# Will this change to a Trainium2 kernel pass its check?

The kernel runs 3 model parts in a row (aimv2, helium, llama1b) on the 8 cores of one Trainium2 chip. It is written with Tile and Bass and kept as a source tree under src/, which a build step joins into one file. The check builds it, runs it in the instruction-level simulator with the race detector on, and compares the outputs with a reference. The source before the change passes.

## The change

~~~diff
--- a/src/common/stream.py
+++ b/src/common/stream.py
@@ -1,5 +1,5 @@
-RING = 12
-WINDOW = 4
+RING = 8
+WINDOW = 3
 class Stream:
     def __init__(self, tc):
         self.tc, self.nc = tc, tc.nc
--- a/src/helium/loads.py
+++ b/src/helium/loads.py
@@ -6,12 +6,12 @@
     w, first = ((b.wqkv, 0), (b.wtwin, 1024))[half]
     for c, n, name in ((0, HEADS * P, "helium_w_q"), (HEADS * P, P, "helium_w_k"), (HEADS * P + P, P, "helium_w_v")):
         src = ins[name][first : first + 1024, :].rearrange("(k p) c -> p k c", p=P)
-        loads += pieces(w, w[:, :, c : c + n], src, 1024 // n)
+        loads.append((w, w[:, :, c : c + n], src))
     if half:
         for raw, name in ((b.cosn, "helium_cos"), (b.sinn, "helium_sin")):
             loads.append((raw, raw[:], ins[name][:, :].rearrange("(t p) c -> p t c", p=P)))
     k.stream.load("load_helium", loads, after=after)
 def load_back(k, b, after):
     src = k.ins["helium_w_o"][:, :].rearrange("(k p) c -> p k c", p=P)
-    k.stream.load("load_helium_o", pieces(b.wo, b.wo[:], src, 4), after=after)
+    k.stream.load("load_helium_o", pieces(b.wo, b.wo[:], src, 8), after=after)
 
--- a/src/llama1b/loads.py
+++ b/src/llama1b/loads.py
@@ -4,17 +4,17 @@
 def load_cache(k, c, which, after):
     tensor, name = {"k": (c.kc, "llama1b_k_past"), "v": (c.vc, "llama1b_v_past")}[which]
     src = k.ins[name][:, 0, :, :].rearrange("b (p t) e -> p b t e", p=P)
-    k.stream.load("load_cache", pieces(tensor, tensor[:], src, 4), after=after)
+    k.stream.load("load_cache", pieces(tensor, tensor[:], src, 8), after=after)
 def load_front(k, c, after):
     ins, loads = k.ins, []
     for first, n, name in ((0, HEADS * HEAD, "q"), (HEADS * HEAD, HEAD, "k"), ((HEADS + 1) * HEAD, HEAD, "v")):
         src = ins[f"llama1b_w_{name}"][:, :].rearrange("(k p) c -> p k c", p=P)
         for w, tiles in ((c.wqkv[0], slice(0, FIRST)), (c.wqkv[1], slice(FIRST, KT))):
-            loads += pieces(w, w[:, :, first : first + n], src[:, tiles, :], 1280 // n)
+            loads.append((w, w[:, :, first : first + n], src[:, tiles, :]))
     for raw, name in ((c.cosn, "cos"), (c.sinn, "sin")):
         loads.append((raw, raw[:], ins[f"llama1b_{name}"][0:1, :].to_broadcast([SEQS, 32])))
     k.stream.load("load_llama1b", loads, after=after)
 def load_back(k, c, after):
     src = k.ins["llama1b_w_o"][:, :].rearrange("(k p) c -> p k c", p=P)
-    k.stream.load("load_llama1b_o", pieces(c.wo, c.wo[:], src, 4), after=after)
+    k.stream.load("load_llama1b_o", pieces(c.wo, c.wo[:], src, 8), after=after)
 
~~~

## Review

The diff lowers RING from 12 to 8 and WINDOW from 4 to 3 in src/common/stream.py, and changes how loads are split into pieces. This first listing asks which lines of src/ use RING, WINDOW, pieces or the stream's load method.

~~~text
$ grep -rnE 'RING|WINDOW|pieces\(|stream\b' src
src/aimv2/loads.py:13:    k.stream.load("load_gains", first, queue="scalar")
src/aimv2/loads.py:14:    k.stream.load("load_entry", rows + projections)
src/aimv2/loads.py:20:    k.stream.load("load_mlp", [
src/common/core.py:4:from src.common.stream import Stream
src/common/core.py:12:        self.stream = Stream(tc)
src/common/stream.py:1:RING = 12
src/common/stream.py:2:WINDOW = 4
src/common/stream.py:6:        self.ring = [tc.alloc_semaphore(f"load{i}") for i in range(RING)]
src/common/stream.py:7:        self.total = [0] * RING
src/common/stream.py:10:        done, count, engine, window = {}, {}, getattr(self.nc, queue), WINDOW if after else 0
src/common/stream.py:14:                done[self.ring[self.next % RING], 16] = [t[:] for t in after]
src/common/stream.py:15:            listed = {(self.next + j) % RING for j in range(len(loads))}
src/common/stream.py:17:                i, behind = self.next % RING, (self.next - window) % RING
src/common/stream.py:25:def pieces(tensor, dst, src, step):
src/llama1b/loads.py:1:from src.common.stream import pieces
src/llama1b/loads.py:7:    k.stream.load("load_cache", pieces(tensor, tensor[:], src, 4), after=after)
src/llama1b/loads.py:13:            loads += pieces(w, w[:, :, first : first + n], src[:, tiles, :], 1280 // n)
src/llama1b/loads.py:16:    k.stream.load("load_llama1b", loads, after=after)
src/llama1b/loads.py:19:    k.stream.load("load_llama1b_o", pieces(c.wo, c.wo[:], src, 4), after=after)
src/helium/loads.py:1:from src.common.stream import pieces
src/helium/loads.py:9:        loads += pieces(w, w[:, :, c : c + n], src, 1024 // n)
src/helium/loads.py:13:    k.stream.load("load_helium", loads, after=after)
src/helium/loads.py:16:    k.stream.load("load_helium_o", pieces(b.wo, b.wo[:], src, 4), after=after)
~~~

The listing shows RING and WINDOW used in src/common/stream.py at lines 1 to 17, and load called from src/aimv2/loads.py, src/helium/loads.py and src/llama1b/loads.py. This read asks how a load picks its semaphore, what it waits for, and how pieces cuts a transfer.

~~~text
$ cat -n src/common/stream.py | sed -n '1,45p'
1	RING = 12
2	WINDOW = 4
3	class Stream:
4	    def __init__(self, tc):
5	        self.tc, self.nc = tc, tc.nc
6	        self.ring = [tc.alloc_semaphore(f"load{i}") for i in range(RING)]
7	        self.total = [0] * RING
8	        self.next = 0
9	    def load(self, name, loads, queue="sync", after=()):
10	        done, count, engine, window = {}, {}, getattr(self.nc, queue), WINDOW if after else 0
11	        with self.tc.tile_critical(name=name, done=done):
12	            if after:
13	                engine.keepalive_nop([engine.lower_ap(t[:]) for t in after])
14	                done[self.ring[self.next % RING], 16] = [t[:] for t in after]
15	            listed = {(self.next + j) % RING for j in range(len(loads))}
16	            for tensor, dst, src in loads:
17	                i, behind = self.next % RING, (self.next - window) % RING
18	                if window:
19	                    engine.wait_ge(self.ring[behind], count.get(behind, 0 if behind in listed else self.total[behind]))
20	                self.next += 1
21	                count[i] = count.get(i, 0) + 16
22	                self.total[i] += 16
23	                engine.dma_start(dst, src).then_inc(self.ring[i], 16)
24	                done.setdefault((self.ring[i], count[i]), []).append(tensor[:])
25	def pieces(tensor, dst, src, step):
26	    n = dst.shape[1]
27	    return [(tensor, dst[:, i : min(i + step, n)], src[:, i : min(i + step, n)]) for i in range(0, n, step)]
~~~

src/common/stream.py lines 10 to 24 show slot i as next modulo RING, a wait on the slot WINDOW places behind only when after is given, and window 0 otherwise. Hazard one: a load without a window that lists more than 8 transfers reuses a slot unguarded. How many transfers does each call in src/aimv2/loads.py list, and which pass after?

~~~text
$ cat -n src/aimv2/loads.py | sed -n '1,40p'
1	from src.aimv2.config import TILES
2	from src.common import gains
3	from src.common.types import P, ds
4	def load_entry(k, p):
5	    ins, x = k.ins, k.ins["aimv2_x"]
6	    rows = [(p.x[t], p.x[t][:], x[t * P : (t + 1) * P, :]) for t in range(TILES)]
7	    first = gains.loads(k, k.gains.first, gains.FIRST)
8	    projections = []
9	    for part, w in enumerate((p.w1a, p.w1b)):
10	        for i, name in enumerate(("aimv2_w_q", "aimv2_w_k", "aimv2_w_v")):
11	            src = ins[name][part * 512 : part * 512 + 512, :].rearrange("(k p) c -> p k c", p=P)
12	            projections.append((w, w[:, :, i, :], src))
13	    k.stream.load("load_gains", first, queue="scalar")
14	    k.stream.load("load_entry", rows + projections)
15	def load_rest(k, p):
16	    ins = k.ins
17	    own = ins["aimv2_x"][:, ds(k.pid * P, P)].rearrange("(t p) c -> p t c", p=P)
18	    k.nc.gpsimd.dma_start(p.xs[:], own)
19	    down = ins["aimv2_w_down"]
20	    k.stream.load("load_mlp", [
21	        (p.wo, p.wo[:], ins["aimv2_w_o"][:, :].rearrange("(k p) c -> p k c", p=P)),
22	        (p.wg, p.wg[:], ins["aimv2_w_gate"][:, :].rearrange("(k p) c -> p k c", p=P)),
23	        (p.wu, p.wu[:], ins["aimv2_w_up"][:, :].rearrange("(k p) c -> p k c", p=P)),
24	        (p.wd, p.wd[:, 0:2, :], down[0 : 2 * P, :].rearrange("(k p) c -> p k c", p=P)),
25	        (p.wd, p.wd[0:96, 2, :], down[2 * P :, :]),
26	        *gains.loads(k, k.gains.second, gains.SECOND),
27	    ])
~~~

The lines show rows, six projections and five load_mlp entries without after in src/aimv2/loads.py, plus gains lists, so slots could repeat past 8; by the diff, helium now lists three transfers, plus two if half is set. Which values do TILES and the gains lists have?

~~~text
$ grep -rnE '^(TILES|HEADS|FIRST|SECOND|KT|SEQS|HEAD|P|[A-Z_, ]+) *=' src
src/main.py:2:EIGHT = ("core_a", "core_b", "hbm")
src/aimv2/config.py:1:TOKENS, WIDTH, HEAD, HIDDEN = 512, 1024, 128, 352
src/aimv2/config.py:2:TILES = TOKENS // 128
src/aimv2/config.py:3:ORDER = (1, 2, 3, 0)
src/aimv2/config.py:4:KT = WIDTH // 128
src/aimv2/config.py:5:EPS = 1e-05
src/aimv2/config.py:6:SCALE = 0.088388348
src/aimv2/config.py:7:GAIN_A, GAIN_M = 0, 8
src/aimv2/config.py:8:HID = ((0, 128), (128, 128), (256, 96))
src/aimv2/config.py:9:STAT = 0
src/aimv2/plan.py:5:ENTRY = {
src/aimv2/plan.py:10:SQUARES = per(TILES, "sq", [P, KT, P], BF16)
src/aimv2/plan.py:11:WEIGHTS = {
src/aimv2/plan.py:19:SOFTMAX = {**per(TILES, "P", [P, TOKENS], BF16), **per(TILES, "PT", [P, TILES, P], BF16)}
src/aimv2/plan.py:20:HEADS = {
src/aimv2/plan.py:25:ROWS = {
src/aimv2/plan.py:30:WORK = {
src/aimv2/plan.py:46:DOWN = {**per(TILES, "dns", [P, KT, P], BF16), **per(TILES, "hidT", [P, 3, P], BF16)}
src/aimv2/plan.py:47:RECEIVE = {
src/aimv2/fold.py:4:BANK = (4, 2, 2, 2)
src/aimv2/attention.py:5:TURN = (4, 7)
src/aimv2/attention.py:6:MIX = (5, 6)
src/aimv2/mlp_down.py:4:BANKS = (2, 3)
src/aimv2/mlp_up.py:5:GATE, UP = (6, 4, 6, 4), (7, 5, 7, 5)
src/aimv2/mlp_up.py:6:TURN = (0, 1)
src/aimv2/qkv.py:3:Q, K, V = 4, 5, 6
src/common/arena.py:2:SLAB = 206 * 1024
src/common/arena.py:3:BANKS = 8
src/common/arena.py:4:K = 1024
src/common/arena.py:5:ENTRY, ENTRY_KEYS, ENTRY_END = 0, 16 * K, 24 * K
src/common/arena.py:15:CONSTS, CONSTS_END = 132 * K, 136 * K
src/common/arena.py:16:RECEIVE, RECEIVE_END = 136 * K, 206 * K
src/common/gains.py:3:FIRST = (("aimv2_g_a", 8), ("aimv2_g_m", 8))
src/common/gains.py:4:SECOND = (("helium_g_a", 16), ("llama1b_g_a", 16))
src/common/stream.py:1:RING = 12
src/common/stream.py:2:WINDOW = 4
src/common/consts.py:3:NEG = -(2.0**100)
src/common/consts.py:4:STAT = (2.0**-8, 2.0**-10, 2.0**-11)
src/common/consts.py:5:PLACES = {
src/common/exchange.py:6:NODE = 128
(100 lines in all)
~~~

FIRST and SECOND each have two inputs, TILES is 512 over 128, so load_entry lists 4 plus 6 = 10 transfers without a window: with RING 8 two slots repeat in one section. The order of the stream's slots depends on the order of the calls. Where in src/ are load_entry, load_rest, load_front, load_back and load_cache called, and with which after?

~~~text
$ grep -rnE 'load_entry|load_rest|load_front|load_back|load_cache' src
src/aimv2/loads.py:4:def load_entry(k, p):
src/aimv2/loads.py:14:    k.stream.load("load_entry", rows + projections)
src/aimv2/loads.py:15:def load_rest(k, p):
src/schedule.py:47:        (a_loads.load_entry, a),
src/schedule.py:57:        (a_loads.load_rest, a),
src/schedule.py:58:        (h_loads.load_front, b, 0, []),
src/schedule.py:81:        (sq, a, t1, k.dve), (h_loads.load_front, b, 1, [a.sq[1]]), (h_loads.load_back, b, [a.sq[1]]),
src/schedule.py:102:        *front(0)[:1], (l_loads.load_cache, c, "k", [b.sq[0]]), (l_loads.load_front, c, [b.sq[0]]), (l_loads.load_cache, c, "v", [b.sq[0]]),
src/schedule.py:109:        (l_enter.gain, c), (l_loads.load_back, c, [c.xg]), (l_qkv.products, c, 0), (l_enter.sums, c), (l_enter.roots, c), (l_qkv.products, c, 1),
src/llama1b/loads.py:4:def load_cache(k, c, which, after):
src/llama1b/loads.py:7:    k.stream.load("load_cache", pieces(tensor, tensor[:], src, 4), after=after)
src/llama1b/loads.py:8:def load_front(k, c, after):
src/llama1b/loads.py:17:def load_back(k, c, after):
src/helium/loads.py:4:def load_front(k, b, half, after):
src/helium/loads.py:14:def load_back(k, b, after):
~~~

The schedule lines show load_entry, load_rest and the first load_front without after tiles, so without a window. The lists passed by src/aimv2/loads.py lines 7 and 26 come from gains. How many entries does gains.loads return for FIRST and SECOND?

~~~text
$ cat -n src/common/gains.py | sed -n '1,50p'
1	from src.common.arena import wide
2	from src.common.types import BF16, P
3	FIRST = (("aimv2_g_a", 8), ("aimv2_g_m", 8))
4	SECOND = (("helium_g_a", 16), ("llama1b_g_a", 16))
5	class Gains:
6	    def __init__(self, arena_, at, end):
7	        self.first, at = arena_.place("gain_rows1", [16, P], BF16, at, end)
8	        self.second, self.end = arena_.place("gain_rows2", [32, P], BF16, at, end)
9	def loads(k, raw, inputs):
10	    out, row = [], 0
11	    for name, n in inputs:
12	        out.append((raw, raw[row : row + n, :], k.ins[name][:].rearrange("(k p) -> k p", p=P)))
13	        row += n
14	    return out
15	def turn(k, number, which):
16	    nc, bank, columns = k.nc, k.bank[number], getattr(k.consts, f"gains{which}")
17	    raw = (k.gains.first, k.gains.second)[which - 1]
18	    rows = raw.shape[0]
19	    k.take(k.pe, number)
20	    n = k.pe.add(nc.tensor.transpose(wide(bank)[:, 0:rows], raw[:], k.consts.ident[0:rows, 0:rows]))
21	    k.pe.over(raw)
22	    k.dve.wait(n)
23	    k.give(k.dve.add(nc.vector.tensor_copy(columns[:], wide(bank)[:, 0:rows])), number, f"gains{which}")
24	    k.dve.over(bank)
~~~

The done map in src/common/stream.py is handed to tile_critical, and the meaning of its counts decides the semaphore hazards. Do the pages in docs/ state whether two transfers on one semaphore can be partly complete together?

~~~text
$ grep -rnE '[Ss]emaphore race|race detector|then_inc|done=' docs
(library or docs, not printed)
~~~

The grep over docs/ pointed to docs/trainium-docs/programming-models/02-tile.md lines 118 to 143 and to 05-dma-engines.md line 145. What does the Tile page say about the base of done counts and about reused semaphores?

~~~text
$ cat -n docs/trainium-docs/programming-models/02-tile.md | sed -n '116,185p'
(library or docs, not printed)
~~~

For sections with done=, 02-tile.md says that listed values are relative to the entry, that this core's increment of a listed semaphore is held until the count of the section before is full, and that the kernel orders the instructions of a body among themselves. What does 05-dma-engines.md from line 145 say about an increment of 16 and several transfers on one semaphore?

~~~text
$ cat -n docs/trainium-docs/engines/05-dma-engines.md | sed -n '127,156p'
(library or docs, not printed)
~~~

05-dma-engines.md lines 145 to 152 say two transfers in flight on one semaphore may meet a wait early. Under RING 8, load_entry places x[0] and the k part of w1b on slot 2, and x[1] and its v part on slot 3. Which lines in src/aimv2 read or hold x, w1a and w1b?

~~~text
$ grep -rnE '\bp\.(x|w1a|w1b)\b|a\.(x|w1a|w1b)\b|"w1[ab]"|per\(TILES, "x"' src
src/aimv2/norm.py:8:        inst = norms.square_rows(nc, p.h[t][:], mean, p.x[t][:], WIDTH)
src/aimv2/norm.py:10:        inst = norms.square_rows_with_eps(nc, p.h[t][:], mean, p.x[t][:], WIDTH, EPS)
src/aimv2/norm.py:12:    lane.over(p.x[t], p.h[t], p.ssq[i])
src/aimv2/norm.py:27:        p.at["scaled", t] = k.dve.add(norms.scale_rows(k.nc, k.nc.vector, p.h[t][:], p.x[t][:], r))
src/aimv2/norm.py:28:        k.dve.over(p.x[t], p.h[t], p.r[first // 2])
src/aimv2/plan.py:6:    **per(TILES, "x", [P, KT * P], BF16),
src/aimv2/plan.py:12:    "w1a": ([P, KT // 2, 3, P], BF16),
src/aimv2/plan.py:13:    "w1b": ([P, KT // 2, 3, P], BF16),
src/aimv2/loads.py:6:    rows = [(p.x[t], p.x[t][:], x[t * P : (t + 1) * P, :]) for t in range(TILES)]
src/aimv2/loads.py:9:    for part, w in enumerate((p.w1a, p.w1b)):
src/aimv2/qkv.py:6:        tensor = (p.w1a, p.w1b)[i // 4]
src/aimv2/qkv.py:18:        w = (p.w1a, p.w1b)[i // 4][:, i % 4, :, :]
src/aimv2/qkv.py:27:    pe.over(p.w1a, p.w1b, p.hT, q, kk, v)
~~~

src/aimv2/norm.py lines 8 to 10 read x, and src/aimv2/qkv.py reads w1b. Apart from slots, the diff widens the transfers, to whole weight parts and to eight entries of the second axis. Which values do HEADS, FIRST, KT and SEQS have in llama1b?

~~~text
$ grep -rnE 'HEADS|KT|FIRST|SEQS|PAST|wo"|kc"|wqkv|wtwin' src/llama1b
src/llama1b/mix.py:3:from src.llama1b.config import HEAD, HEADS, PAST, ROWS, SEQS, TILES
src/llama1b/mix.py:11:    own = wide(bank)[0:SEQS, TILES * ROWS : (TILES + 1) * ROWS]
src/llama1b/mix.py:14:    n = pe.add(nc.tensor.transpose(own, c.weights[:, PAST:], ident[0:ROWS, 0:ROWS]))
src/llama1b/mix.py:26:    for b in range(SEQS):
src/llama1b/mix.py:27:        cols = slice(b * HEADS, (b + 1) * HEADS)
src/llama1b/mix.py:29:            last = b == SEQS - 1 and t == TILES - 1
src/llama1b/mix.py:42:        rhs = c.mixT[:].rearrange("e (b h s) -> e s h b", b=SEQS, s=2)[:, s, :, :]
src/llama1b/mix.py:43:        inst = nc.tensor.matmul(bank[:, 0 : 2 * SEQS], matrix, rhs, start=s == 0, stop=s == 1)
src/llama1b/mix.py:47:    k.give(act.add(nc.scalar.copy(c.mixs[:], bank[:, 0 : 2 * SEQS].rearrange("p (h b) -> p h b", h=2))), BANK)
src/llama1b/config.py:1:SEQS, WIDTH, HEAD, HEADS, PAST = 16, 2048, 64, 4, 512
src/llama1b/config.py:2:KT = 16
src/llama1b/config.py:3:FIRST = 10
src/llama1b/config.py:4:TILES = PAST // 128
src/llama1b/config.py:5:PAIRS = SEQS // 2
src/llama1b/config.py:6:COLUMNS = (HEADS + 2) * HEAD
src/llama1b/config.py:7:ROWS = SEQS * HEADS
src/llama1b/project.py:2:from src.llama1b.config import KT, OUT, SEQS
src/llama1b/project.py:5:    nc, out = k.nc, k.bank[BANK][0:SEQS, 0:OUT]
src/llama1b/project.py:7:    matmul.accumulate(nc, out, [(c.mixR[:, i // 2, i % 2, :], c.wo[:, i, :]) for i in range(KT)], stop=False)
src/llama1b/plan.py:4:from src.llama1b.config import COLUMNS, FIRST, HEAD, HEADS, KT, OUT, PAIRS, PAST, ROWS, SEQS, TILES
src/llama1b/plan.py:6:    "kc": ([P, SEQS, TILES, HEAD], BF16),
src/llama1b/plan.py:7:    "vc": ([P, SEQS, TILES, HEAD], BF16),
src/llama1b/plan.py:8:    "keysT": ([P, PAIRS, PAST], BF16),
src/llama1b/plan.py:10:FRONT_A = {"wqkv0": ([P, FIRST, COLUMNS], BF16)}
src/llama1b/plan.py:11:FRONT_B = {"wqkv1": ([P, KT - FIRST, COLUMNS], BF16)}
src/llama1b/plan.py:12:BACK = {"wo": ([P, KT, OUT], BF16)}
src/llama1b/plan.py:13:EARLY = {"cosn": ([SEQS, 32], BF16), "sinn": ([SEQS, 32], BF16), "xs": ([P, 2, SEQS], BF16)}
src/llama1b/plan.py:15:    "cosf": ([SEQS, 2, 32], F32),
src/llama1b/plan.py:16:    "sinf": ([SEQS, 2, 32], F32),
src/llama1b/plan.py:17:    "sq": ([P, KT, SEQS], BF16),
src/llama1b/plan.py:18:    "xg": ([P, KT, SEQS], BF16),
src/llama1b/plan.py:19:    "raw": ([SEQS, COLUMNS], F32),
src/llama1b/plan.py:20:    "turnA": ([SEQS, HEADS + 1, HEAD], F32),
src/llama1b/plan.py:21:    "turnB": ([SEQS, HEADS + 1, HEAD], F32),
src/llama1b/plan.py:22:    "turned": ([SEQS, HEADS + 1, HEAD], BF16),
src/llama1b/plan.py:24:    "knew": ([P, SEQS], BF16),
src/llama1b/plan.py:25:    "vnew": ([SEQS, HEAD], BF16),
src/llama1b/plan.py:26:    "weights": ([ROWS, PAST + SEQS], BF16),
src/llama1b/plan.py:28:    "ownT": ([SEQS, ROWS], BF16),
src/llama1b/plan.py:30:    "mixs": ([P, 2, SEQS], BF16),
(80 lines in all)
~~~

The helium config and plan give the sizes of the transfers left whole by the diff. Which values stand there for HEADS, wqkv, wtwin and wo?

~~~text
$ grep -rnE 'HEADS|wqkv|wtwin|"wo"|KT' src/helium
src/helium/norm.py:3:from src.helium.config import EPS, KT, SCALE, STAT, z_tile
src/helium/norm.py:15:    n = k.pe.add(matmul.accumulate(k.nc, bank[:, 0:1], [(b.sq[t % 2][:, j, :], column) for j in range(KT)]))
src/helium/config.py:1:TOKENS, HEAD, HEADS = 384, 128, 2
src/helium/config.py:3:KT = 8
src/helium/config.py:5:OUT_KT = 16
src/helium/project.py:3:from src.helium.config import HEADS, OUT, OUT_KT
src/helium/project.py:13:    matmul.accumulate(nc, out, [(b.mixR[t][:, i // HEADS, i % HEADS, :], b.wo[:, i, :]) for i in range(OUT_KT)], stop=False)
src/helium/plan.py:4:from src.helium.config import COLUMNS, HEADS, KT, OUT, OUT_KT, TILES
src/helium/plan.py:6:    "wqkv": ([P, KT, COLUMNS], BF16),
src/helium/plan.py:7:    "wtwin": ([P, KT, COLUMNS], BF16),
src/helium/plan.py:8:    "wo": ([P, OUT_KT, OUT], BF16),
src/helium/plan.py:15:    "qkT": ([P, HEADS + 1, TILES * P], BF16),
src/helium/plan.py:21:    **per(TILES, "mixs", [P, HEADS, P], BF16),
src/helium/plan.py:25:    **per(TILES * HEADS, "nmax", [P, 1], F32),
src/helium/plan.py:26:    **per(TILES * HEADS, "rsum", [P, 1], F32),
src/helium/plan.py:27:    **per(TILES * HEADS, "rinv", [P, 1], F32),
src/helium/plan.py:30:SQUARES = per(2, "sq", [P, KT, P], BF16)
src/helium/plan.py:33:    **per(TILES, "mixR", [P, CORES, HEADS, P], BF16),
src/helium/plan.py:42:        self.lay(ROTARY, self.lay(SOFTMAX, arena.SOFTMAX1, arena.HEADS1), arena.HEADS1)
src/helium/plan.py:43:        self.lay(SQUARES, arena.HEADS1, arena.HIDDEN1)
src/helium/attention.py:4:from src.helium.config import HEADS
src/helium/attention.py:7:    return (t * HEADS + h) % 3
src/helium/attention.py:9:    nc, number, i, keys = k.nc, SCORES[t][h], t * HEADS + h, (t + 1) * P
src/helium/attention.py:13:    nc.tensor.matmul(bank[:, 0:keys], b.qkT[:, h, t * P : keys], b.qkT[:, HEADS, 0:keys], start=True, stop=False)
src/helium/attention.py:24:    nc, number, i, keys = k.nc, TURN[h], t * HEADS + h, (t + 1) * P
src/helium/attention.py:40:    nc, number, i = k.nc, SCORES[t][h], t * HEADS + h
src/helium/weights.py:7:        n = k.act.add(k.nc.scalar.activation(b.wtwin[:, i, :], b.wtwin[:, i, :], ACT.Copy, scale=high))
src/helium/weights.py:10:            b.wqkv[:, i, :], b.wqkv[:, i, :], low, b.wtwin[:, i, :], ALU.mult, ALU.add))
src/helium/weights.py:11:    k.dve.over(b.wqkv, b.wtwin)
src/helium/loads.py:3:from src.helium.config import HEADS
src/helium/loads.py:6:    w, first = ((b.wqkv, 0), (b.wtwin, 1024))[half]
src/helium/loads.py:7:    for c, n, name in ((0, HEADS * P, "helium_w_q"), (HEADS * P, P, "helium_w_k"), (HEADS * P + P, P, "helium_w_v")):
src/helium/qkv.py:3:from src.helium.config import HEADS, KT, z_tile
src/helium/qkv.py:5:N = HEADS + 1
src/helium/qkv.py:14:        k.pe.wait(*(b.at.get(("added", j)) for j in range(KT)))
src/helium/qkv.py:15:    for h in (range(HEADS), range(HEADS, N))[part]:
src/helium/qkv.py:16:        inst = matmul.accumulate(nc, raw[:, h * P : (h + 1) * P], [(b.wqkv[:, j, h * P : (h + 1) * P], z[:, j, :]) for j in range(KT)])
src/helium/qkv.py:18:        inst = matmul.accumulate(nc, raw[:, N * P :], [(z[:, j, :], b.wqkv[:, j, N * P :]) for j in range(KT)])
src/helium/qkv.py:20:    k.pe.over(received, b.wqkv, raw)
~~~

The config lines give SEQS 16, KT 16 and helium OUT_KT 16, so the helium and llama1b lists fit 8 slots. No printed detector line states its rule, so the report's class is likely rather than seen. Does the check report slots 2 and 3 of load_entry as a semaphore race?

## Verdict

1. The change reduces the semaphores from 12 to 8 and the window from 4 to 3, and makes transfers larger.
2. src/common/stream.py lines 10 and 18 apply the window only if after is given; aimv2/loads.py line 14 gives none.
3. load_gains takes slots 0 and 1. load_entry has 4 rows plus 6 projections = 10 transfers: before on slots 2 to 11, each its own; now on 2 to 7, 0 to 3. So x[0] shares slot 2 with the k part of w1b, and x[1] shares slot 3 with its v part.
4. By the Tile page, Tile does not order a body's instructions among themselves; with done=, its wait of an increment for the count of the section before on the same listed semaphore covers slots 0 and 1, filled by load_gains, not 2 and 3. The DMA page says that with two transfers in flight on one semaphore, increments of the later one can help to meet a wait meant for the earlier one. Readers of x[0] and x[1] (aimv2/norm.py lines 8 to 10) wait for 16 while nothing orders the second increment.
5. load_mlp lists 7 and the first load_front 3: no repeat inside either.
6. Windowed lists hold at most 8; so none repeats a slot inside its own section; each transfer waits for the one three behind, and these waits point to earlier transfers.
7. Tiles and their places are not edited; the widened transfers cover the same bytes under the same tile.
8. Open: the detector's exact class. A semaphore race weighs most.

Forecast: semaphore race.

## The check

~~~text
tile_stack_aimv2_helium_llama1b.py: 44 modules, 1505 lines
E   concourse.bass_interp.WorkerRaceCondition: Worker process crashed during simulation: 1 (exit code 1), 2 (exit code 1), 3 (exit code 1), 4 (exit code 1), 5 (exit code 1), 6 (exit code 1), 7 (exit code 1), 8 (exit code 1)
E   Worker 1 raised bass_rust.SemaphoreRace: SP (I-347) increments semaphore 107:load2 from 16 to 32 and is not ordered after Activation (I-383)'s wait for it >= 16, which can be met by SP (I-339) (incremented it to 16) and also by this update: on hardware the wait may pass after either.
E   (The other workers' errors are in this exception's `raised`, and on stderr.)
1 failed
~~~

## Finding the cause

Yes: the check reported a semaphore race on load2, SP's increment from 16 to 32 against Activation's wait for 16. Slot 2 is named, with no other slot in the printed output. The remedy is a ring of ten, the number of transfers that load_entry lists. Does the kernel then pass with the window of 3 and the larger transfers kept?

The message names semaphore load2: Activation waits for 16, SP's I-339 brings it to 16, and SP's I-347 brings it to 32 without being ordered after that wait. src/aimv2/loads.py line 14 lists 4 rows and 6 projections, 10 transfers, and passes no after, so src/common/stream.py line 10 sets window to 0 and line 18 adds no wait. load_gains has taken slots 0 and 1. With RING = 8 the sequence is slots 2 to 7, then 0 to 3, so the ninth transfer, the k part of w1b, shares load2 with x[0], the likely object of the Activation wait. The changed line RING = 8 set it off. RING = 10 gives all ten transfers their own slots; two of them reuse load_gains slots across a section edge. Both sections list these semaphores in done=, and by 02-tile.md the later increments are then held until the earlier section's count is full.

~~~diff
--- a/src/common/stream.py
+++ b/src/common/stream.py
@@ -1,4 +1,4 @@
-RING = 8
+RING = 10
 WINDOW = 3
 class Stream:
     def __init__(self, tc):
~~~

The build likely succeeds and the check likely passes: no section then repeats a slot, since load_entry lists ten transfers and the windowed lists at most eight. The ring stays smaller than 12, and the window of 3 and the larger transfers remain.

~~~text
tile_stack_aimv2_helium_llama1b.py: 44 modules, 1505 lines
Relative error of output 0 in the simulator: 4.038e-03
Relative error of output 1 in the simulator: 6.257e-03
Relative error of output 2 in the simulator: 7.531e-03
1 passed
~~~

## Why

In src/aimv2/loads.py, load_entry lists four rows and six projections without `after`, so src/common/stream.py sets the window to 0 and issues no wait between them. With RING = 8, load_gains takes slots 0 and 1, and the ten transfers take slots 2 to 7 and then 0 to 3, so x[0] and the k part of w1b share load2. The check reported a SemaphoreRace: SP's increment of load2 from 16 to 32 was not ordered after Activation's wait for 16; that this wait is for x[0] is likely, not printed. Changing RING alone to 10 passed, with WINDOW = 3 and the larger transfers kept.

In these versions, load_entry's ten unwindowed transfers failed on a ring of eight semaphores and held on rings of ten and twelve, where no two of the ten shared one.

Read before the verdict: src/common/stream.py:1-45, src/aimv2/loads.py:1-40, src/common/gains.py:1-50, docs/trainium-docs/programming-models/02-tile.md:116-185, docs/trainium-docs/engines/05-dma-engines.md:127-156.
